# Will this change to a Trainium2 kernel pass its check?

The kernel runs 4 model parts in a row (deberta, fastc, griffin, zamba) on the 8 cores of one Trainium2 chip. It is written with Tile and Bass and kept as a source tree under src/, which a build step joins into one file. The check builds it, runs it in the instruction-level simulator with the race detector on, and compares the outputs with a reference. The source before the change passes.

## The change

~~~diff
--- a/src/common/matmul.py
+++ b/src/common/matmul.py
@@ -16,10 +16,13 @@
 def residual(k, parts, diag, x):
     for lo, ps in parts:
         k.nc.tensor.matmul(ps, lhsT=diag, rhs=x[:, lo : lo + ps.shape[1]], start=True, stop=False)
-def narrow(k, parts, stay, weight, n_k, rows=(), last=LAST, opened=False):
+def narrow(k, parts, stay, weight, n_k, rows=(), last=LAST, opened=False, turned=()):
     for i, (tile, q, at) in enumerate(rows):
         for lo, ps in parts:
             add_row(k, ps, (tile, q, at + lo), start=i == 0 and not opened)
+    for i, tile in enumerate(turned):
+        lo, ps = [part for part in parts if part[0] <= 128 * i][-1]
+        k.nc.tensor.matmul(ps[:, 128 * i - lo : 128 * i - lo + 128], lhsT=tile[:], rhs=k["ident"][:], start=False, stop=False)
     def step(kt, lo, ps):
         k.nc.tensor.matmul(ps, lhsT=stay(kt), rhs=weight(kt)[:, lo : lo + ps.shape[1]], start=kt == 0 and not rows and not opened, stop=kt == n_k - 1)
     split = max(0, n_k - last)
--- a/src/common/mlp.py
+++ b/src/common/mlp.py
@@ -11,11 +11,11 @@
     def __init__(self, name, up, ups, down, n_k, n_m, func, up_row, rows):
         self.name, self.up, self.ups, self.down, self.n_k, self.n_m = name, up, ups, down, n_k, n_m
         self.func, self.up_row, self.rows = func, up_row, rows
-def feed_forward(k, b, parts, hT, hid, wide, turned, between=None, opened=False):
+def feed_forward(k, b, parts, hT, hid, wide, turned, between=None, opened=False, add=False):
     first(k, b, hT, hid, [k.ps(i, [128, CHUNK], F32) for i in wide], [k.ps(i, [128, TILES, hid.shape[2]], BF) for i in turned])
     if between:
         between()
-    narrow(k, parts, lambda m: hid[:, m, :], b.down, b.n_m, b.rows, opened=opened)
+    narrow(k, parts, lambda m: hid[:, m, :], b.down, b.n_m, b.rows, opened=opened, turned=hT if add else ())
 def first(k, b, hT, hid, wide, turned):
     nc, n, chunks, half = k.nc, hid.shape[2], b.n_m // TILES, b.n_k // 2
     order = [kt for i in range(half) for kt in (i, half + i)]
--- a/src/deberta/mlp.py
+++ b/src/deberta/mlp.py
@@ -6,16 +6,18 @@
 def run(k, between):
     k.stream.advance("d.mlp")
     hid, hT = k.sb("d_hid", [128, KF, OWN]), k["d_hTs"]
-    parts = pieces(k, (0, 1), OWN, D)
+    parts = pieces(k, (0, 7), OWN, D)
     def up(kt, c):
         return k.stream.get(f"d_up{c // 2}")[:, kt, c % 2 * CHUNK : (c % 2 + 1) * CHUNK]
-    block = Block("d_up", up, [k.stream.get(f"d_up{i}") for i in range(3)], lambda m: k.stream.get(f"d_down{m // 8}")[:, m % 8, :], KD, KF, AF.Gelu_apprx_tanh, k["d_bups"], (k["d_ba"], k["d_bdown"]))
-    feed_forward(k, block, parts, hT, hid, (2, 3, 6), (4, 5), lambda: (k.table(ROOT), between()))
+    block = Block("d_up", up, [k.stream.get(f"d_up{i}") for i in range(3)], lambda m: k.stream.get(f"d_down{m // 8}")[:, m % 8, :], KD, KF, AF.Gelu_apprx_tanh, k["d_bups"], (k["d_bdown"],))
+    feed_forward(k, block, parts, hT, hid, (2, 3, 6), (4, 5), lambda: (k.table(ROOT), between()), add=True)
     k.stream.advance("d.end")
-    y, n, y0 = k.sb("d_y2", [OWN, D], F32), k.sb("d_n2", [OWN, D], F32), k.sb("y0", [OWN, D])
-    mean, rstd = norms.layer_stats(k, y[:], EPS, parts, k["d_x1"][:], 10)
-    def columns(lo, hi):
-        norms.affine(k, y0[:, lo:hi], n[:, lo:hi], y[:, lo:hi], mean, rstd, k["d_gm"][:, lo:hi], k["d_bm"][:, lo:hi])
-    columns(0, NEXT)
-    return lambda: columns(NEXT, D)
+    n, y0 = k.sb("d_n2", [OWN, D], F32), k.sb("y0", [OWN, D])
+    mean, rstd = norms.layer_stats(k, None, EPS, parts, dummies=10)
+    def columns(lo, ps):
+        own = slice(lo, lo + ps.shape[1])
+        norms.affine(k, y0[:, own], n[:, own], ps, mean, rstd, k["d_gm"][:, own], k["d_bm"][:, own])
+    assert parts[1][0] == NEXT
+    columns(*parts[0])
+    return lambda: columns(*parts[1])
 
--- a/src/deberta/output.py
+++ b/src/deberta/output.py
@@ -1,6 +1,6 @@
 from src.common import norms
 from src.common.arena import Banks
-from src.common.kit import AF, ALU, F32, ds
+from src.common.kit import AF, ds
 from src.common.matmul import narrow, pieces, residual
 from src.deberta.config import D, EPS, KD, OWN
 def run(k):
@@ -20,5 +20,4 @@
     cols = k["d_cols_"]
     norms.turn_affine(k, Banks(k, [4, 5]), n[:], [t[:] for t in hT], lambda i: cols.at("ga", i), lambda i: cols.at("ba", i))
     k.table(AF.Gelu_apprx_tanh)
-    nc.vector.tensor_tensor(out=k.sb("d_x1", [OWN, D], F32)[:], in0=n[:], in1=k["d_ga"][:], op=ALU.mult)
 
--- a/src/deberta/plan.py
+++ b/src/deberta/plan.py
@@ -3,8 +3,8 @@
 from src.common.columns import Columns, row, rows_of
 from src.common.stream import Load
 from src.deberta.config import D, FF, HPC, KD, KF, OWN, Q, TOKENS, WID
-GAINS = {"ga": "g_a", "gm": "g_m", "bm": "b_m"}
-ROWS = {"bo": "b_o", "ba": "b_a", "bdown": "b_down"}
+GAINS = {"gm": "g_m", "bm": "b_m"}
+ROWS = {"bo": "b_o", "bdown": "b_down"}
 BAND = TOKENS + Q - 128
 def spans():
     out = [
@@ -15,8 +15,8 @@
         Span("d_mix01", 2 * Q * 2, "d.attn", "d.out"), Span("d_mix2", 2 * Q * 2, "d.attn", "d.out"),
         *(Span(f"d_mixr{i}", 8 * OWN * 2, "d.attn", "d.out") for i in range(2)), *(Span(f"d_mixo{i}", 4 * OWN * 2, "d.out") for i in range(2)),
         Span("d_n", D * 2, "d.out", "d.mlp"), Span("d_hT", OWN * 2, "d.out", "d.mlp", copies=KD),
-        Span("d_x1", D * 4, "d.out", "d.end"), Span("d_hid", KF * 96 * 2, "d.mlp", "d.mlp"),
-        Span("d_y2", D * 4, "d.end", "f.ffn1"), Span("d_n2", D * 4, "d.end", "f.ffn1"), Span("y0", D * 2, "d.end", "f.out"),
+        Span("d_hid", KF * 96 * 2, "d.mlp", "d.mlp"),
+        Span("d_n2", D * 4, "d.end", "f.ffn1"), Span("y0", D * 2, "d.end", "f.out"),
     ]
     out += vectors.spans("d", {n: D for n in GAINS} | {"rows1": len(ROWS) * D}, "d.in", "f.ffn1")
     out += Columns.spans("d_cols", 6 + 2 * KD, "d.in", "d.qkv", "d.mlp")
--- a/src/fastc/inputs.py
+++ b/src/fastc/inputs.py
@@ -50,7 +50,7 @@
         out = k.sb(table, [128, 768])[:].rearrange("p (u r t) -> p u r t", r=8, t=RUN)
         k.nc.scalar.activation(out=out, in_=ps[:].rearrange("p (r u t) -> p u r t", r=8, t=RUN), func=AF.Copy, scale=k["f_sign"][:, i : i + 1])
 def build(k):
-    k["f_cols_"].build(k, 7)
+    k["f_cols_"].build(k, 1)
     cols, diag = k["f_cols_"], k.sb("f_diag", [128, TAPS, KD, 128])
     for j in range(TAPS):
         for f in range(KD):
~~~

## Review

The change moves one DeBERTa accumulator bank from 1 to 7, drops d_x1 and d_y2, and moves the f_cols_ build from bank 7 to bank 1. Which files make up src/?

~~~text
$ wc -l src/*
     1 src/NAME
   206 src/build.py
    65 src/common/arena.py
    44 src/common/columns.py
    24 src/common/consts.py
    24 src/common/counts.py
    36 src/common/exchange.py
    15 src/common/export.py
    29 src/common/fold.py
    36 src/common/kit.py
    33 src/common/matmul.py
    43 src/common/mlp.py
    59 src/common/norms.py
    22 src/common/pipeline.py
    32 src/common/rms.py
   129 src/common/softmax.py
    64 src/common/stream.py
     8 src/common/taps.py
    34 src/common/vectors.py
    17 src/common/warm.py
    36 src/deberta/attention.py
    15 src/deberta/config.py
    51 src/deberta/inputs.py
    20 src/deberta/mlp.py
    23 src/deberta/output.py
    40 src/deberta/plan.py
    43 src/deberta/qkv.py
    44 src/fastc/attention.py
     9 src/fastc/config.py
    54 src/fastc/conv.py
    29 src/fastc/ffn.py
    57 src/fastc/inputs.py
     7 src/fastc/output.py
    58 src/fastc/plan.py
    72 src/fastc/qkv.py
     8 src/fastc/tail.py
    18 src/griffin/channels.py
    13 src/griffin/config.py
    62 src/griffin/inproj.py
    32 src/griffin/inputs.py
    59 src/griffin/mlp.py
    16 src/griffin/output.py
    57 src/griffin/plan.py
    49 src/griffin/recurrent.py
     9 src/main.py
   169 src/schedule.py
    13 src/zamba/config.py
    85 src/zamba/inproj.py
    50 src/zamba/inputs.py
    35 src/zamba/output.py
    40 src/zamba/plan.py
    69 src/zamba/ssd.py
  2263 total
~~~

The listing shows src/schedule.py with 169 lines. The order in which d.mlp, f_cols_ and the banks are used is probably decided there. In which order are the DeBERTa and FastConformer phases issued?

~~~text
$ cat -n src/schedule.py | sed -n '1,80p'
1	from contextlib import ExitStack
2	from src.common import consts, export, mlp, warm
3	from src.common.arena import Arena, Banks
4	from src.common.counts import CountSets
5	from src.common.kit import AF, ROOT, Kit
6	from src.common.stream import Stream
7	from src.deberta import attention as d_attention
8	from src.deberta import inputs as d_inputs
9	from src.deberta import mlp as d_mlp
10	from src.deberta import output as d_output
11	from src.deberta import plan as d_plan
12	from src.deberta import qkv as d_qkv
13	from src.deberta.config import STAGES as D_STAGES
14	from src.fastc import attention as f_attention
15	from src.fastc import conv as f_conv
16	from src.fastc import ffn as f_ffn
17	from src.fastc import inputs as f_inputs
18	from src.fastc import output as f_output
19	from src.fastc import plan as f_plan
20	from src.fastc import qkv as f_qkv
21	from src.fastc import tail as f_tail
22	from src.fastc.config import STAGES as F_STAGES
23	from src.griffin import channels as g_channels
24	from src.griffin import inproj as g_inproj
25	from src.griffin import inputs as g_inputs
26	from src.griffin import mlp as g_mlp
27	from src.griffin import output as g_output
28	from src.griffin import plan as g_plan
29	from src.griffin import recurrent as g_recurrent
30	from src.griffin.config import STAGES as G_STAGES
31	from src.zamba import inproj as z_inproj
32	from src.zamba import inputs as z_inputs
33	from src.zamba import output as z_output
34	from src.zamba import plan as z_plan
35	from src.zamba import ssd as z_ssd
36	from src.zamba.config import STAGES as Z_STAGES
37	STAGES = D_STAGES + F_STAGES + G_STAGES + Z_STAGES
38	def load_inputs(k):
39	    d_inputs.load(k)
40	    f_inputs.load(k)
41	def load_later_inputs(k):
42	    g_inputs.load(k)
43	    z_inputs.load(k)
44	def build_griffin(k):
45	    k["g_cols_"].build(k, 4)
46	    g_inputs.build(k)
47	    k.table(ROOT)
48	def build_zamba(k):
49	    k["z_cols_"].build(k, 6)
50	    z_inputs.build(k)
51	def deberta(k):
52	    d_inputs.turn_x(k)
53	    d_qkv.first(k)
54	    d_attention.run(k)
55	    k.rank("scalar")
56	    k.table(ROOT)
57	    f_inputs.patterns(k)
58	    f_inputs.spread_tables(k)
59	    z_inputs.load_steps(k)
60	    load_later_inputs(k)
61	    d_output.run(k)
62	    return d_mlp.run(k, lambda: f_inputs.build(k))
63	def fastc(k, rest):
64	    y0 = export.rows(k, 0, 96, 768)
65	    f_qkv.expect(k, y0)
66	    def behind_norm():
67	        rest()
68	        z_inputs.patterns(k)
69	    f_ffn.first(k, lambda: build_griffin(k), behind_norm)
70	    f_qkv.run(k, lambda: (f_inputs.turn(k), build_zamba(k)))
71	    f_attention.run(k)
72	    f_output.run(k)
73	    f_conv.run(k)
74	    export.store(k, 0, y0)
75	    z_inputs.fold_weights(k)
76	    k.t["y1_root"] = y1 = export.rows(k, 1, 96, 512)
77	    g_inproj.expect(k, y1)
78	    f_ffn.second(k, lambda: (g_inputs.fold_weights(k), k.table(ROOT)))
79	    f_tail.run(k)
80	def griffin(k):
~~~

Line 62 returns the deferred second part of y0 from d_mlp.run, and line 67 calls it inside f_ffn.first; build_griffin is passed at line 69 too. With the change that part reads PSUM bank 7 late. Which banks does f_ffn.first take, and when?

~~~text
$ cat -n src/fastc/ffn.py | sed -n '1,29p'
1	from src.common import norms
2	from src.common.arena import Banks
3	from src.common.kit import AF, ALU, F32
4	from src.common.matmul import pieces, residual
5	from src.common.mlp import CHUNK, Block, feed_forward
6	from src.fastc.config import D, EPS, KD, KF, OWN
7	def block(k, i, x, row, finish, between, meanwhile, parts=(), jobs=0, dummies=0, double=None):
8	    cols = k["f_cols_"]
9	    n, hT, hid = k.sb("f_n", [OWN, D]), norms.turned_tiles(k, "f_hT1", KD, OWN), k.sb(f"f_hid{i}", [128, KF, OWN])
10	    mean, rstd = norms.layer_stats(k, x, EPS, parts, dummies=dummies, jobs=jobs)
11	    norms.normalize(k, n[:], parts[0][1] if parts else x, mean, rstd)
12	    norms.turn_affine(k, Banks(k, [4, 5]), n[:], [t[:] for t in hT], lambda f: cols.at(f"g_f{i}", f), lambda f: cols.at(f"b_f{i}", f))
13	    k.table(AF.Silu)
14	    meanwhile()
15	    down = pieces(k, (0,), OWN, D)
16	    if double is not None:
17	        residual(k, down, k["twice"][:OWN, :OWN], double)
18	    def up(kt, c):
19	        return k.stream.get(f"f_up{i}{c // 2}")[:, kt, c % 2 * CHUNK : (c % 2 + 1) * CHUNK]
20	    body = Block(f"f_up{i}", up, [k.stream.get(f"f_up{i}{c}") for c in range(2)], lambda m: k.stream.get(f"f_dn{i}{m // 8}")[:, m % 8, :], KD, KF, AF.Silu, k[f"f_bups{i}"], (row,))
21	    feed_forward(k, body, down, hT, hid, (1, 2, 3), (6, 7), between, double is not None)
22	    finish(down)
23	def first(k, between, meanwhile):
24	    block(k, 1, k["y0"][:, :D], k["f_bf1"], lambda down: k.t.update(f_twice1=down), between, meanwhile, dummies=7, double=k["y0"])
25	def second(k, between):
26	    x3, x4 = k.sb("f_x3", [OWN, D], F32), k.sb("f_x4", [OWN, D], F32)
27	    def finish(down):
28	        k.nc.vector.scalar_tensor_tensor(out=x4[:], in0=down[0][1], scalar=0.5, in1=x3[:], op0=ALU.mult, op1=ALU.add)
29	    block(k, 2, None, k["f_bf2"], finish, between, lambda: k.nc.vector.tensor_copy(out=x3[:], in_=k["f_sum3"][0][1]), k["f_sum3"], jobs=0, dummies=8)
~~~

src/fastc/ffn.py line 14 calls meanwhile before line 21 takes bank 7, so the deferred read precedes that allocation. The change passes None to layer_stats in place of y. What do layer_stats, affine and turn_affine do with the parts and the PSUM operands?

~~~text
$ cat -n src/common/norms.py | sed -n '1,59p'
1	from src.common import warm
2	from src.common.arena import Span
3	from src.common.kit import AF, ALU, F32, ROOT
4	CHUNK = 256
5	WARM_BANK, WARM = 3, 9
6	def spans(first, last):
7	    return [Span("ln_stats", 24 * 3, first, last, copies=2), Span("ln_mv", 8, first, last, copies=2), Span("ln_rstd", 4, first, last, copies=2)]
8	def rstd_of(k, var, n, eps, scale=1.0):
9	    r = k.sb("ln_rstd", [128, 1], F32)
10	    k.nc.scalar.activation(out=r[:n], in_=var, func=ROOT, bias=k[f"eps{eps}"][:n], scale=scale)
11	    return r[:n]
12	def layer_stats(k, x, eps, parts=(), add=None, dummies=WARM, jobs=0):
13	    k.idle(jobs, True)
14	    warm.keep(k, WARM_BANK, dummies)
15	    parts = parts or ((0, x),)
16	    n, width = parts[0][1].shape[0], sum(ps.shape[1] for _, ps in parts)
17	    st, mv = k.sb("ln_stats", [128, width // CHUNK, 6], F32), k.sb("ln_mv", [128, 2], F32)
18	    for lo, ps in parts:
19	        hi = lo + ps.shape[1]
20	        if add is not None:
21	            k.nc.vector.tensor_tensor(out=x[:, lo:hi], in0=ps, in1=add[:, lo:hi], op=ALU.add)
22	        for at in range(lo, hi, CHUNK):
23	            src = ps[:, at - lo : at - lo + CHUNK] if add is None else x[:, at : at + CHUNK]
24	            k.nc.vector.bn_stats(out=st[:n, at // CHUNK, :], in_=src)
25	    k.nc.vector.bn_aggr(out=mv[:n], in_=st[:n].rearrange("p a b -> p (a b)"))
26	    return mv[:n, 0:1], rstd_of(k, mv[:n, 1:2], n, eps)
27	def normalize(k, out, x, mean, rstd):
28	    k.nc.vector.tensor_scalar(out=out, in0=x, scalar1=mean, scalar2=rstd, op0=ALU.subtract, op1=ALU.mult)
29	def affine(k, out, between, x, mean, rstd, gain, bias):
30	    k.nc.vector.scalar_tensor_tensor(out=between, in0=x, scalar=mean, in1=gain, op0=ALU.subtract, op1=ALU.mult)
31	    k.nc.vector.scalar_tensor_tensor(out=out, in0=between, scalar=rstd, in1=bias, op0=ALU.mult, op1=ALU.add)
32	def turn(k, banks, src, tiles, evac, order=None, groups=1):
33	    n = src.shape[0]
34	    perm = k["ident"][:n, :n] if order is None else order
35	    step, out = -(-tiles // groups), []
36	    for lo in range(0, tiles, step):
37	        hi = min(tiles, lo + step)
38	        ps = banks.take([128, hi - lo, n], src.dtype)
39	        for i in range(lo, hi):
40	            k.nc.tensor.transpose(ps[:, i - lo, :], src[:, i * 128 : (i + 1) * 128], perm)
41	        out.append((lo, ps))
42	    for lo, ps in out:
43	        evac(lo, ps)
44	def turned_tiles(k, name, count, n):
45	    return [k.sb(name, [128, n]) for _ in range(count)]
46	def pair_tile(k, name, tiles, n):
47	    tile = k.sb(name, [128, tiles // 2, n, 2])
48	    return tile[:].rearrange("p k t j -> p k (t j)"), [tile[:, f // 2, :, f % 2] for f in range(tiles)]
49	def pair_part(tile, f, first, n):
50	    return tile[:, f // 2, :].rearrange("p (t j) -> p t j", j=2)[:, first : first + n, f % 2]
51	def turn_affine(k, banks, src, outs, gain, bias, order=None):
52	    def evac(lo, ps):
53	        for j in range(ps.shape[1]):
54	            i = lo + j
55	            if lo == 0:
56	                k.nc.vector.tensor_scalar(out=outs[i], in0=ps[:, j, :], scalar1=gain(i), scalar2=bias(i), op0=ALU.mult, op1=ALU.add)
57	            else:
58	                k.nc.scalar.activation(out=outs[i], in_=ps[:, j, :], func=AF.Identity, bias=bias(i), scale=gain(i))
59	    turn(k, banks, src, len(outs), evac, order, 2)
~~~

Which banks does feed_forward take before and after between is called?

~~~text
$ cat -n src/common/mlp.py | sed -n '1,43p'
1	from src.common.arena import Span
2	from src.common.kit import BF, F32
3	from src.common.matmul import narrow
4	from src.common.vectors import add_row
5	CHUNK = 512
6	TILES = CHUNK // 128
7	ACTS = 3
8	def spans(first, last):
9	    return [Span("mlp_act", 2 * CHUNK, first, last, copies=ACTS)]
10	class Block:
11	    def __init__(self, name, up, ups, down, n_k, n_m, func, up_row, rows):
12	        self.name, self.up, self.ups, self.down, self.n_k, self.n_m = name, up, ups, down, n_k, n_m
13	        self.func, self.up_row, self.rows = func, up_row, rows
14	def feed_forward(k, b, parts, hT, hid, wide, turned, between=None, opened=False):
15	    first(k, b, hT, hid, [k.ps(i, [128, CHUNK], F32) for i in wide], [k.ps(i, [128, TILES, hid.shape[2]], BF) for i in turned])
16	    if between:
17	        between()
18	    narrow(k, parts, lambda m: hid[:, m, :], b.down, b.n_m, b.rows, opened=opened)
19	def first(k, b, hT, hid, wide, turned):
20	    nc, n, chunks, half = k.nc, hid.shape[2], b.n_m // TILES, b.n_k // 2
21	    order = [kt for i in range(half) for kt in (i, half + i)]
22	    acts = [k.sb("mlp_act", [128, CHUNK], BF) for _ in range(ACTS)]
23	    counts, done = k.counts.take(), {}
24	    acted, turns, copied = {}, {}, {}
25	    with k.tc.tile_critical(name=b.name, done=done):
26	        for c in range(chunks + 1):
27	            if c < chunks:
28	                ps, act = wide[c % len(wide)], acts[c % ACTS]
29	                counts.wait("pe", acted.get(c - len(wide)))
30	                add_row(k, ps[:n], b.up_row(c), start=True)
31	                for kt in order:
32	                    inst = nc.tensor.matmul(ps[:n], lhsT=hT[kt][:], rhs=b.up(kt, c), start=False, stop=kt == order[-1])
33	                counts.wait("act", counts.tick("pe", inst))
34	                acted[c] = counts.tick("act", nc.scalar.activation(out=act[:n], in_=ps[:n], func=b.func))
35	            if c:
36	                ps, act = turned[c % len(turned)], acts[(c - 1) % ACTS]
37	                counts.wait("pe", acted[c - 1])
38	                counts.wait("pe", copied.get(c - 1 - len(turned)))
39	                for i in range(TILES):
40	                    inst = nc.tensor.transpose(ps[:, i, :], act[:n, i * 128 : (i + 1) * 128], k["ident"][:n, :n])
41	                counts.wait("dve", counts.tick("pe", inst))
42	                copied[c - 1] = counts.tick("dve", nc.vector.tensor_copy(out=hid[:, (c - 1) * TILES : c * TILES, :], in_=ps[:]))
43	        done.update(counts.done([*hT, hid, *acts, *wide, *turned, *b.ups, k["pick"], k["ident"], b.up_row(0)[0]]))
~~~

done lists hT, and the new matmuls read hT after that block. The output step of DeBERTa is where d_hTs is set. Is hT written with gain and bias already in it, and in which banks does the step work?

~~~text
$ cat -n src/deberta/output.py | sed -n '1,23p'
1	from src.common import norms
2	from src.common.arena import Banks
3	from src.common.kit import AF, ALU, F32, ds
4	from src.common.matmul import narrow, pieces, residual
5	from src.deberta.config import D, EPS, KD, OWN
6	def run(k):
7	    nc, w = k.nc, k.stream.get("d_wo")
8	    parts, steps = pieces(k, (0, 1), OWN, D), []
9	    residual(k, parts, k["ident"][:OWN, :OWN], k["d_xown"])
10	    for i, n in enumerate((128, 64)):
11	        own, halves = k.sb(f"d_mixo{i}", [n, 4, OWN]), k[f"d_mixr{i}"][:].rearrange("p (g u) t -> p g (u t)", u=2)
12	        nc.vector.tensor_copy(out=own[:], in_=halves[:, :, ds(k.rank("vector") // 4 * OWN, OWN)])
13	        steps += [(own[:, g, :], w[:n, 4 * i + g, :]) for g in range(4)]
14	    narrow(k, parts, lambda i: steps[i][0], lambda i: steps[i][1], len(steps), (k["d_bo"],), 2, True)
15	    n = k.sb("d_n", [OWN, D])
16	    mean, rstd = norms.layer_stats(k, None, EPS, parts, dummies=11)
17	    for lo, ps in parts:
18	        norms.normalize(k, n[:, lo : lo + ps.shape[1]], ps, mean, rstd)
19	    k.t["d_hTs"] = hT = norms.turned_tiles(k, "d_hT", KD, OWN)
20	    cols = k["d_cols_"]
21	    norms.turn_affine(k, Banks(k, [4, 5]), n[:], [t[:] for t in hT], lambda i: cols.at("ga", i), lambda i: cols.at("ba", i))
22	    k.table(AF.Gelu_apprx_tanh)
23	    nc.vector.tensor_tensor(out=k.sb("d_x1", [OWN, D], F32)[:], in0=n[:], in1=k["d_ga"][:], op=ALU.mult)
~~~

Hazards now named: bank 7 shared before or during d.mlp, bank 1 shared by f_cols_, and hT read after the critical block. What do the Arena.ps and Banks lines of the arena file say about a bank's tag and offset?

~~~text
$ cat -n src/common/arena.py | sed -n '49,80p'
49	        self.sbuf = stack.enter_context(tc.tile_pool(name="arena", bufs=1))
50	        self.psum = stack.enter_context(tc.tile_pool(name="banks", bufs=1, space=bass.MemoryType.PSUM))
51	    def sb(self, name, shape, dtype):
52	        off, nbytes, copies = self.plan[name]
53	        i = self.turn.get(name, 0)
54	        self.turn[name] = i + 1
55	        return self.sbuf.tile(shape, dtype, name=f"{name}_{i}", tag=f"{name}_{i}", offset=off + nbytes * (i % copies))
56	    def ps(self, bank, shape, dtype):
57	        i = self.turn["bank"] = self.turn.get("bank", 0) + 1
58	        return self.psum.tile(shape, dtype, name=f"ps{i}", tag=f"ps{i}", offset=bank * BANK_BYTES)
59	class Banks:
60	    def __init__(self, kit, banks, width=1):
61	        self.kit, self.banks, self.width, self.i = kit, banks, width, 0
62	    def take(self, shape, dtype):
63	        bank = self.banks[self.i % len(self.banks)]
64	        self.i += 1
65	        return self.kit.ps(bank, shape, dtype)
~~~

src/deberta/plan.py ends d_hT at d.mlp, yet f_inputs.build runs inside d.mlp before the new hT reads. At which stage do the spans of f_diag and f_cols_ begin?

~~~text
$ cat -n src/fastc/plan.py | sed -n '1,58p'
1	from src.common import norms, softmax, vectors
2	from src.common.arena import Span
3	from src.common.columns import Columns, row, rows_of
4	from src.common.stream import Load
5	from src.fastc.config import D, FF, HD, HEADS, KD, KF, OWN, RUN, TAPS, TOKENS, WIN
6	GAINS = {"gout": "g_out", "bout": "b_out"}
7	ROWS = {"bf1": "b_f1down", "bo": "b_o", "bpw2": "b_pw2", "bf2": "b_f2down"}
8	def spans():
9	    s = Span
10	    out = [
11	        s("f_n", D * 2, "f.ffn1", "f.end", copies=2), s("f_hT", KD * OWN * 2, "f.ffn1", "f.attn"), s("f_hT1", WIN * 2, "f.ffn1", "f.end", copies=2 * KD),
12	        s("f_bup1", FF // 4 * 2, "d.in", "f.ffn1"), s("f_bup2", FF // 4 * 2, "d.in", "f.ffn2"), s("f_hid1", KF * OWN * 2, "f.ffn1"), s("f_hid2", KF * OWN * 2, "f.ffn2"),
13	        s("f_x1", D * 4, "f.qkv", "f.out"),
14	        s("f_hall", 2 * TOKENS * 2, "f.ffn1", "f.attn", copies=KD // 2),
15	        s("f_cs", 6 * 32 * 2, "d.in", "d.out", copies=2), s("f_cs4", 6 * 128 * 2, "d.out", "f.qkv", copies=2), s("f_C", TOKENS * 2, "f.qkv"), s("f_S", TOKENS * 2, "f.qkv"),
16	        s("f_sign", 8, "d.out", "f.qkv"), s("f_mask", 40, "d.out", "f.conv"), s("f_side", 8, "d.out", "f.conv"),
17	        s("f_perm", WIN * 2, "d.out", "f.conv"), s("f_diag", TAPS * KD * 256, "d.mlp", "f.conv"),
18	        s("f_rot", 384 * 4, "f.qkv", copies=4), s("f_qT", TOKENS, "f.qkv", "f.attn", copies=2), s("f_kT", TOKENS * 2, "f.qkv", "f.attn"),
19	        s("f_va", 6 * HD * 2, "f.qkv", "f.attn"), s("f_mix", 10 * WIN * 2, "f.attn", "f.out"), s("f_mixr", HD // RUN * WIN * 2, "f.ffn1", "f.out"),
20	        s("f_x2", D * 4, "f.conv", "f.ffn2"), s("f_sig", KD * WIN * 4, "f.conv"), s("f_uT", KD * WIN * 2, "f.conv"),
21	        s("f_sT", KD * OWN * 2, "f.conv"), s("f_cv", D * 4, "f.conv"), s("f_x3", D * 4, "f.ffn2", "f.end"),
22	        s("f_x4", D * 4, "f.end"), s("f_n5", D * 4, "f.end"), s("y1", D * 2, "f.end", "g.end"),
23	    ]
24	    out += vectors.spans("f", {n: D for n in GAINS} | {"rows1": len(ROWS) * D}, "d.in", "f.end")
25	    out += Columns.spans("f_cols", 87, "d.in", "d.end", "f.end")
26	    return out + softmax.spans("f.attn", "f.attn", 384) + norms.spans("f.ffn1", "f.end")
27	def columns(ins):
28	    def v(name):
29	        return ins["fastc_" + name]
30	    def swap(x):
31	        return x[32:64], x[0:32]
32	    entries = [(n, rows_of(v(n))) for n in ("g_f1", "b_f1", "g_a", "b_a", "g_c", "b_c", "b_pw1", "g_dw", "b_dw", "g_f2", "b_f2")]
33	    entries.append(("taps", [(0, v("taps").rearrange("j (f w) -> (j f) w", w=128))]))
34	    entries += [("bv", row(v("b_v"))), ("bqk", row(v("b_q"), v("b_k"))), ("bsw", row(*swap(v("b_q")), *swap(v("b_k"))))]
35	    return Columns("f_cols", entries)
36	def loads(ins):
37	    every = slice(None)
38	    def tiles(name):
39	        return ins["fastc_" + name].rearrange("(k p) n -> p k n", p=128)
40	    def whole(name, shape, src, when, until):
41	        return Load(name, shape, [((every,) * len(shape), src)], when, until)
42	    def ffn(i, when_up, when_down, until):
43	        up, down = tiles(f"w_f{i}up"), tiles(f"w_f{i}down")
44	        out = [whole(f"f_up{i}{c}", [128, KD, 1024], up[:, :, c * 1024 : (c + 1) * 1024], when_up, until) for c in range(FF // 1024)]
45	        return out + [whole(f"f_dn{i}{c}", [128, 8, D], down[:, c * 8 : (c + 1) * 8, :], when_down, until) for c in range(KF // 8)]
46	    wq, wk, wv = tiles("w_q"), tiles("w_k"), tiles("w_v")
47	    parts = [wq, wk, wq[:, :, 32:64], wq[:, :, 0:32], wk[:, :, 32:64], wk[:, :, 0:32], wv]
48	    pieces, c = [], 0
49	    for ap in parts:
50	        pieces.append(((every, every, slice(c, c + ap.shape[2])), ap))
51	        c += ap.shape[2]
52	    wo = ins["fastc_w_o"].rearrange("(h a b) n -> h b a n", h=HEADS, b=RUN)
53	    wo = [((slice(h * RUN, (h + 1) * RUN), every, every), wo[h]) for h in range(HEADS)]
54	    mid = [
55	        Load("f_qkv", [128, KD, c], pieces, "d.mlp", "f.attn"), Load("f_wo", [128, HD // RUN, D], wo, "d.mlp", "f.out", whole=True),
56	        whole("f_pw1", [128, KD, 1024], tiles("w_pw1"), "d.mlp", "f.conv"), whole("f_pw2", [128, KD, D], tiles("w_pw2"), "d.mlp", "f.conv"),
57	    ]
58	    return ffn(1, "d.out", "d.out", "f.ffn1") + mid + ffn(2, "d.end", "f.qkv", "f.ffn2")
~~~

src/fastc/plan.py begins f_diag at d.mlp and f_cols at d.in, so neither may lie on d_hT, which ends at d.mlp. Arena.ps gives each bank use its own tag with offset bank times 2048. Which pages of docs describe tile offsets?

~~~text
$ grep -rnE 'tile_critical|done=|offset=|releas|start=' docs
(library or docs, not printed)
~~~

Deferred jobs could also take a bank between d_mlp.run and the deferred columns. Which lines of src/fastc name a bank or a deferred job?

~~~text
$ grep -rnE 'k\.ps\(|Banks\(|pieces\(k|spread\(k|warm\.|\.build\(k|later\(|idle\(|def expect|_sums?\(k|open\(' src/fastc
src/fastc/output.py:4:    parts, w, got = pieces(k, (0,), WIN, D), k.stream.get("f_wo"), k["f_mixr"]
src/fastc/inputs.py:45:        vectors.spread(k, "f_" + name, k["f_" + name], D, (7,))
src/fastc/inputs.py:47:        ps = k.ps(2 + i, [128, 768], BF)
src/fastc/inputs.py:53:    k["f_cols_"].build(k, 7)
src/fastc/conv.py:13:    norms.turn_affine(k, Banks(k, [4, 5]), n[:], [t[:] for t in hT], lambda f: cols.at("g_c", f), lambda f: cols.at("b_c", f), order=k["f_perm"][:])
src/fastc/conv.py:28:    wide(k, Banks(k, [2, 3, 6, 7]), 2 * KD, WIN, weight, lambda kt: hT[kt][:], KD, evac)
src/fastc/conv.py:34:    ps = k.ps(1, [128, D], F32)
src/fastc/conv.py:37:    parts = pieces(k, (0,), OWN, D)
src/fastc/conv.py:42:    banks = Banks(k, [4, 5])
src/fastc/attention.py:9:    nc, banks, bias = k.nc, [k.ps(bank, [128, 512], F32) for bank in (6, 7)], k["f_cols_"].at("bv")
src/fastc/attention.py:44:    warm.keep(k, 3, 9)
src/fastc/ffn.py:12:    norms.turn_affine(k, Banks(k, [4, 5]), n[:], [t[:] for t in hT], lambda f: cols.at(f"g_f{i}", f), lambda f: cols.at(f"b_f{i}", f))
src/fastc/ffn.py:15:    down = pieces(k, (0,), OWN, D)
src/fastc/qkv.py:9:def expect(k, root):
src/fastc/qkv.py:12:    k.open(root, **{f"hall{i}": tile[:, 0] for i, tile in enumerate(halls)}, first=every[0], last=every[1], mix=k.sb("f_mixr", [128, HD // RUN, WIN])[:])
src/fastc/qkv.py:18:    norms.turn_affine(k, Banks(k, [4, 5]), n[:], parts, lambda f: cols.at("g_a", f), lambda f: cols.at("b_a", f))
src/fastc/qkv.py:41:    banks = Banks(k, [0, 1, 2, 3])
src/fastc/qkv.py:71:    warm.keep(k, 3, WAIT)
~~~

Removing spans may move the offsets, so tiles that other cores write may now lie on the bytes of d_hT, whose last reader is now later. src/schedule.py line 65 runs f_qkv.expect. What does the exchange file pass to the collective?

~~~text
$ cat -n src/common/exchange.py | sed -n '1,36p'
1	from concourse import mybir
2	from concourse.libnrt import PhysicalAddress, get_dma_mask_from_physical, logical_to_physical_core_id
3	CORES = 8
4	GROUPS = [list(range(CORES))]
5	ROOT_ENGINES = 8
6	def route_to_root(arm):
7	    rank = arm.logical % CORES
8	    root = logical_to_physical_core_id(arm.logical - rank, arm.node_id_4, trn_type="TRN2")
9	    free = get_dma_mask_from_physical(arm.pa.phys, root)
10	    usable = [e for e in range(16) if free >> e & 1]
11	    first = rank * ROOT_ENGINES
12	    mask = sum(1 << usable[(first + i) % len(usable)] for i in range(ROOT_ENGINES))
13	    return rank, PhysicalAddress.from_phys(root), mask
14	class Part:
15	    def __init__(self, buf, place, src=None):
16	        self.buf, self.place, self.src = buf, place, src
17	class Window:
18	    def __init__(self, kit, dsts, roots=()):
19	        self.kit, self.dsts, self.roots = kit, dsts, roots
20	        outs = [*dsts.values()] + [root.buf for root in roots]
21	        self.block = kit.tc.collective(replica_groups=GROUPS, shared_outs=outs, sems=len(outs))
22	        self.cc = self.block.__enter__()
23	        self.sems = dict(zip([*dsts, *range(len(roots))], self.cc.sems))
24	    def post(self, name, src, **pattern):
25	        cc, dst, sem = self.cc, self.dsts[name], self.sems[name]
26	        inc = cc.remote_dma_broadcast_einops(dst, src, remote_sem=sem, **pattern)
27	        cc.wait_inc(sem, inc, acquire=[dst])
28	    def deliver(self, src, i=0):
29	        cc, root, sem = self.cc, self.roots[i], self.sems[i]
30	        for arm in self.kit.tc.SwitchCoreId([mybir.EngineType.Pool]):
31	            rank, pa, mask = route_to_root(arm)
32	            cc.remote_dma(root.place(rank), src, remote_sem=sem, pid=pa.pnc, routing_id=pa.rid, dma_engine_mask=mask)
33	            if rank == 0:
34	                cc.wait_inc(sem, CORES * ROOT_ENGINES, acquire=[root.buf])
35	    def close(self):
36	        self.block.__exit__(None, None, None)
~~~

Window passes shared_outs to the collective, the grep of src/fastc lists no bank in f_qkv.expect, and src/fastc/ffn.py line 21 takes bank 7 next. The docs grep pointed to docs/trainium-docs/programming-models/02-tile.md line 48 on tiles with offsets. Which users does the first write of an overlapping tile wait for?

~~~text
$ cat -n docs/trainium-docs/programming-models/02-tile.md | sed -n '46,68p'
(library or docs, not printed)
~~~

For tiles placed with offset=, docs 02-tile.md line 48 has the first write of a tile wait for the last use of those tiles that were written before it on the same bytes. Offsets after the span removal and the numeric tolerance remain open.

## Verdict

1. The change adds hT turned back by an identity multiply instead of d_x1 and the b_a row, keeps y in PSUM banks 0 and 7, and builds f_cols_ in bank 1.
2. Values: output.py line 21 puts gain ga and bias ba into hT, so hT turned back is the old residual plus b_a, rounded to bf16. The b_down row opens each part with start. The tolerance was not seen.
3. Bank 7: the deferred columns run in meanwhile (ffn.py line 14), before line 21 takes bank 7. The listed fastc banks show no earlier taker. The first write waits for the last use by the offset rule.
4. Bank 1: output.py's second part is normalized before f_cols_ arrives; the next taker is fastc's feed_forward.
5. hT: the section only reads hT, and so do the later multiplies, so these reads need no order between them; hT is written earlier, in output.py. The d_hT span reaches d.mlp, f_diag starts at d.mlp, and advance to d.end follows narrow.
6. Weightiest risk: bank 7 is written before f_qkv.expect opens a collective, and afterwards it is read and then written through another tile; with a tc.block() around that read and that write, 02-tile.md line 63 has the compile stop with a deadlock. Likely f_sum3 in bank 0 does the same across g_inproj.expect, whose body was not read, so this stays open but light.
7. Open: the new span layout was not computed; fewer bytes likely fit.

Forecast: passes.

## The check

~~~text
tile_stack_deberta_fastc_griffin_zamba.py: 50 modules, 2112 lines
Relative error of output 0 in the simulator: 3.778e-03
Relative error of output 1 in the simulator: 4.934e-03
Relative error of output 2 in the simulator: 7.207e-03
Relative error of output 3 in the simulator: 8.201e-03
1 passed
~~~

## What the pass rests on

The check passed with output 0 at 3.778e-03, so the layout, the rounding and the bank moves held. The safety seems to rest on the deferred columns reading bank 7 before src/fastc/ffn.py line 21 takes that bank. Does the build still find an order when src/schedule.py calls rest after f_ffn.first?

The changed kernel leaves the last 256 columns of DeBERTa's result in PSUM bank 7 until rest reads them. In src/schedule.py line 67, rest runs before feed_forward of the first fastc block takes bank 7 for its transposes. With rest called after f_ffn.first, the first transpose into bank 7 must wait for the DVE read, while that read stands on DVE behind the section's copies, which wait for those transposes. Tile's scheduler should refuse this cycle at the build. The y0 columns past 512 are not read inside that block.

~~~diff
--- a/src/schedule.py
+++ b/src/schedule.py
@@ -64,9 +64,9 @@
     y0 = export.rows(k, 0, 96, 768)
     f_qkv.expect(k, y0)
     def behind_norm():
-        rest()
         z_inputs.patterns(k)
     f_ffn.first(k, lambda: build_griffin(k), behind_norm)
+    rest()
     f_qkv.run(k, lambda: (f_inputs.turn(k), build_zamba(k)))
     f_attention.run(k)
     f_output.run(k)
~~~

A deadlock at the build is likely: Tile's scheduler should report a tile slot of bank 7 waiting for a release that stands behind the f_up1 section on DVE, and the simulator should not start.

~~~text
tile_stack_deberta_fastc_griffin_zamba.py: 50 modules, 2112 lines
E   concourse.bass_interp.DeadlockException: Deadlock detected!
E   Tile ps51_1374 (needed by I-7348, InstRemoteWaitInc from src/common/mlp.py:25) is waiting for a slot of tag 'ps51' (without tag= or offset=, a tile's tag is its name) of pool 'banks' (bufs=1); live tiles on the bytes of that tag's free slots: ps35_1060.
E   If tiles on the same bytes must be live at the same time, give one of them other bytes, for example with offset= or a larger ring window.
Core 0 deadlocked waiting for tile slot ps51_1374 (space=PSUM, bytes=262144, tag=Some("ps51_banks_100")) in I-7348
(cores stuck: [0]; every core's waits and its program are in check.log)
1 failed
~~~

## Why

The changed kernel passed. In src/deberta/mlp.py, pieces takes banks 0 and 7, and the returned columns read the bank 7 part late. They run as rest (src/schedule.py line 67), through meanwhile (src/fastc/ffn.py line 14), ahead of line 21's feed_forward, which takes bank 7 for transposes. With rest moved after f_ffn.first, Tile's scheduler reported a deadlock at the build: ps51, needed at src/common/mlp.py line 25, waited for a slot while ps35 was live on its bytes. That ps35 and ps51 are these two uses of bank 7 is likely; the message names no bank. The runs do not isolate the f_cols_ move to bank 1 or the hT multiplies. Here the deferred columns held when called ahead of that feed_forward, before and after the change; with them called after it, the changed kernel failed.

Read before the verdict: src/schedule.py:1-80, src/fastc/ffn.py:1-29, src/common/norms.py:1-59, src/common/mlp.py:1-43, src/deberta/output.py:1-23, src/common/arena.py:49-80, src/fastc/plan.py:1-58, src/common/exchange.py:1-36, docs/trainium-docs/programming-models/02-tile.md:46-68.
